# Will this change to a Trainium2 kernel pass its check?

The kernel runs 3 model parts in a row (beit, dsv2, gptneo) on the 8 cores of one Trainium2 chip. It is written with Tile and Bass and kept as a source tree under src/, which a build step joins into one file. The check builds it, runs it in the instruction-level simulator with the race detector on, and compares the outputs with a reference. The source before the change passes.

## The change

~~~diff
--- a/src/beit/stages.py
+++ b/src/beit/stages.py
@@ -60,12 +60,12 @@
         scatter(cc, 0, t.mixr[:], t.mixT[:], "R p (S c) -> S p R c")
         own_rows(k)
         vectors(k)
-        dsv2.tables(k)
-        dsv2.diagonals(k)
+        dsv2.fold_query(k)
         done = {}
         with tc.tile_critical(name="beit_out", done=done):
             nc.sync.wait_ge(s.pe, 1)
-            k.load(done, "beit.wdn", "dsv2.lift")
+            k.load(done, "beit.wdn", "dsv2.wg2")
+            warm(nc, arena, c, 6, 8)
             at = out_proj.project(nc, arena, c, t, s)
             warm(nc, arena, c, 6, 8)
             at = out_proj.norm(nc, arena, c, t, s, at)
@@ -75,14 +75,14 @@
                                  c.cols_a, c.eps6, *[arena.banks[i] for i in (0, 2, 3, 4, 5, 6, 7)]])
         for p, (dst, src) in enumerate(zip(mlp.landing(t), (t.hs0, t.hs1, t.hs2, t.hs3))):
             gather(cc, (1, 2, 13, 14)[p], flat(dst), src[:].rearrange("p k c -> p (k c)"), hold=p == 3)
+        dsv2.tables(k)
         dsv2.fold_own(k)
-        dsv2.fold_query(k)
         gather(cc, 12, k.d.wkv[:], k.d.wkvs[:])
         done = {}
         with tc.tile_critical(name="beit_mlp", done=done):
             nc.sync.wait_ge(s.pe, 1)
             k.load(done, "dsv2.wg0", "dsv2.wg0")
-            warm(nc, arena, c, 6, 3)
+            warm(nc, arena, c, 6, 6)
             at = mlp.up(nc, arena, c, t, s)
             done[(s.pe, at[0])] = [t.wup[:], *[x[:] for x in mlp.landing(t)]]
             at = mlp.down(nc, arena, t, s, at)
--- a/src/common/order.py
+++ b/src/common/order.py
@@ -2,10 +2,10 @@
     "beit.x0", "beit.x1", "beit.x2", "beit.x3", "beit.wq", "beit.wk", "beit.wv", "beit.hank0", "beit.hank1",
     "dsv2.wqr", "beit.wo", "beit.wup",
     "beit.bor", "beit.lsr", "dsv2.cos", "dsv2.sin", "dsv2.grow",
-    "beit.wdn", "dsv2.lift",
+    "beit.wdn", "dsv2.lift", "dsv2.wg2",
     "dsv2.wg0",
-    "gptneo.k0", "gptneo.k1", "dsv2.wo", "dsv2.wu0",
-    "dsv2.wg2", "dsv2.wu2", "dsv2.wg1", "dsv2.wu1", "dsv2.sg1", "dsv2.su1", "dsv2.wd0", "dsv2.wd1", "dsv2.wd2", "dsv2.wd3",
+    "gptneo.k0", "gptneo.k1", "dsv2.wo", "dsv2.wu0", "dsv2.wu2",
+    "dsv2.wg1", "dsv2.wu1", "dsv2.sg1", "dsv2.su1", "dsv2.wd0", "dsv2.wd1", "dsv2.wd2", "dsv2.wd3",
     "gptneo.wq", "gptneo.wk", "gptneo.wv", "gptneo.v0", "gptneo.v1", "gptneo.wo",
 )
 NUMBER = {name: n for n, name in enumerate(ORDER)}
--- a/src/dsv2/plan.py
+++ b/src/dsv2/plan.py
@@ -10,8 +10,8 @@
     "dsv2.wg": ("gate", 0, [128, 16, 880], BF16),
     "dsv2.wu": ("up", 0, [128, 16, 880], BF16),
     "dsv2.wd": ("down", 0, [128, 7, 2048], BF16),
-    "dsv2.diag": ("act", 2048, [128, 16, 128], BF16),
-    "dsv2.down": ("act", 6144, [128, 2, 128], BF16),
+    "dsv2.half": ("act", 2048, [128, 3, 384], F32),
+    "dsv2.halfo": ("act", 2048, [128, 576], F32),
     "dsv2.gown": ("const", 9984, [128, 2], F32),
     "dsv2.qtab": ("const", 3200, [128, 384], F32),
     "dsv2.cs": ("const", 4736, [128, 3, 128], BF16),
--- a/src/dsv2/stages.py
+++ b/src/dsv2/stages.py
@@ -16,6 +16,7 @@
         with tc.tile_critical(name="dsv2_entry", done=done):
             nc.sync.wait_ge(s.pe, 3)
             k.load(done, "gptneo.k0", "dsv2.wu0")
+            warm(nc, arena, c, 4, 8)
             at = latents.norm(nc, arena, c, t, s)
             query.piece(nc, arena, t, 0)
             query.piece(nc, arena, t, 1)
@@ -26,7 +27,7 @@
             done[(s.dve, at[2])] = [arena.banks[3][:]]
             at = query.last_piece(nc, arena, t, s, at)
             settle(done, s, at, [t.wqc, t.latn, t.ktmp, t.krot, t.kcs, t.small, t.hT, t.rall, t.rq, t.qn, t.qr, t.qtab,
-                                 c.eye, c.ones32, c.cols_b, c.eps6, *[arena.banks[i] for i in (1, 2, 4, 7)]])
+                                 c.eye, c.ones, c.ones32, c.cols_b, c.eps6, *[arena.banks[i] for i in (1, 2, 4, 7)]])
         gather(cc, 2, beit.flat(t.lat), t.lsrc[:].rearrange("p k c -> p (k c)"))
         beit.rows(k)
         done = {}
--- a/src/dsv2/start.py
+++ b/src/dsv2/start.py
@@ -3,23 +3,19 @@
 def fold_own(k):
     s, t, done = k.s, k.d, {}
     with k.tc.tile_critical(name="dsv2_fold", done=done):
-        at = weights.fold_own(k.nc, k.arena, k.c, t, s, k.on_dve, (0, 0, 0, 0))
-        settle(done, s, at, [t.gown, t.down, t.wkvo, t.wkvs, k.c.eye, k.c.cols_b, k.arena.banks[3], k.arena.banks[7]])
-def diagonals(k):
-    s, t, done = k.s, k.d, {}
-    with k.tc.tile_critical(name="dsv2_diag", done=done):
-        at = weights.diagonals(k.nc, k.c, t, s)
-        settle(done, s, at, [t.diag, k.c.eye, k.c.cols_b])
+        at = weights.fold_own(k.nc, k.c, t, s, k.on_dve)
+        settle(done, s, at, [t.gown, t.halfo, t.wkvo, t.wkvs, k.c.cols_b])
 def fold_query(k):
     s, t, done = k.s, k.d, {}
     with k.tc.tile_critical(name="dsv2_fold_q", done=done):
-        at = weights.fold_query(k.nc, k.arena, k.c, t, s)
-        settle(done, s, at, [t.diag, t.wqr, t.wqc, *[k.arena.banks[i] for i in (0, 1, 2, 6)]])
+        at = weights.fold_query(k.nc, k.c, t, s)
+        settle(done, s, at, [t.half, t.wqr, t.wqc, k.c.cols_b])
 def tables(k):
     s, t, done = k.s, k.d, {}
     with k.tc.tile_critical(name="dsv2_tables", done=done):
         at = weights.tables(k.nc, k.arena, k.c, t, s, config.SCALE, k.on_dve)
-        settle(done, s, at, [t.cs, t.cst, t.kcs, t.tab, t.town, t.grow, t.gates, t.qtab, k.c.eye, k.c.ones, k.arena.banks[1], k.arena.banks[7]])
+        settle(done, s, at, [t.cs, t.cst, t.kcs, t.tab, t.town, t.grow, t.gates, t.qtab, k.c.eye, k.c.ones,
+                             *[k.arena.banks[i] for i in (1, 6, 7)]])
 def landing(k):
     return [k.d.hT[:, p, :, :, :] for p in range(4)]
 
--- a/src/dsv2/weights.py
+++ b/src/dsv2/weights.py
@@ -2,58 +2,49 @@
 from concourse import mybir
 from src.common.consts import first_column
 from src.common.order import NUMBER
-from src.common.pe import accumulate, empty, turn
+from src.common.pe import turn
+from src.common.warm import warm
 from src.common.sems import RING
 ALU = mybir.AluOpType
 ACT = mybir.ActivationFunctionType
-def diagonals(nc, c, t, s):
+def fold_query(nc, c, t, s):
     g = first_column("dsv2_g_a")
-    for j in range(16):
-        d = nc.scalar.activation(t.diag[:, j, :], c.eye[:], ACT.Copy, scale=c.cols_b[:, g + j:g + j + 1])
-    d.then_inc(s.act, 1)
-    return 0, 1, 0, 0
-def fold_query(nc, arena, c, t, s):
     load = NUMBER["dsv2.wqr"]
-    nc.tensor.wait_ge(s.ring[load % RING], 16 * (load // RING + 1))
+    for engine in (nc.scalar, nc.vector):
+        engine.wait_ge(s.ring[load % RING], 16 * (load // RING + 1))
     for k in range(8):
-        out = arena.bank((0, 2, 1, 6)[k % 4], 384)
-        if k >= 4:
-            nc.tensor.wait_ge((s.act, s.dve)[k % 2], k // 2 - 1)
-        nc.tensor.matmul(out, t.diag[:, k, :], t.wqr[:, k, :], start=True, stop=False)
-        nc.tensor.matmul(out, t.diag[:, 8 + k, :], t.wqr[:, 8 + k, :], start=False, stop=True).then_inc(s.pe, 1)
-        (nc.scalar, nc.vector)[k % 2].wait_ge(s.pe, k + 1)
-        empty(nc, s, k % 2 == 0, t.wqc[:, k, :].rearrange("p (h c) -> p h c", h=2)[:, :, 0:192], out.rearrange("p (h c) -> p h c", h=2))
+        half = t.half[:, k % 3, :]
+        if k >= 3:
+            nc.scalar.wait_ge(s.dve, k - 2)
+        nc.scalar.activation(half, t.wqr[:, k, :], ACT.Copy, scale=c.cols_b[:, g + k:g + k + 1]).then_inc(s.act, 1)
+        nc.vector.wait_ge(s.act, k + 1)
+        nc.vector.scalar_tensor_tensor(t.wqc[:, k, :].rearrange("p (h c) -> p h c", h=2)[:, :, 0:192],
+                                       t.wqr[:, 8 + k, :].rearrange("p (h c) -> p h c", h=2), c.cols_b[:, g + 8 + k:g + 9 + k],
+                                       half.rearrange("p (h c) -> p h c", h=2), ALU.mult, ALU.add).then_inc(s.dve, 1)
     w = t.wqc[:, :, :].rearrange("p k (h c) -> p k h c", h=2)
-    nc.vector.wait_ge(s.act, 4)
-    nc.vector.wait_ge(s.dve, 4)
+    nc.vector.wait_ge(s.dve, 8)
     nc.vector.tensor_copy(w[:, :, :, 192:224], w[:, :, :, 160:192])
     nc.vector.tensor_copy(w[:, :, :, 224:256], w[:, :, :, 128:160]).then_inc(s.dve, 1)
-    return 8, 4, 5, 0
-def fold_own(nc, arena, c, t, s, pid, at):
-    pe, act, dve, pool = at
+    return 0, 8, 9, 0
+def fold_own(nc, c, t, s, pid):
     g = first_column("dsv2_g_a")
     gains = c.cols_b[:, g:g + 16].rearrange("p (n k) -> p n k", n=2)
     nc.vector.tensor_copy(t.gown[:].unsqueeze(2), gains[:, :, bass.ds(pid, 1)]).then_inc(s.dve, 1)
-    nc.vector.wait_ge(s.dve, dve + 1)
-    for n in range(2):
-        last = nc.vector.tensor_scalar(t.down[:, n, :], c.eye[:], t.gown[:, n:n + 1], None, ALU.mult)
-    last.then_inc(s.dve, 1)
-    nc.tensor.wait_ge(s.own, 32)
-    nc.tensor.wait_ge(s.dve, dve + 2)
-    for bank, cols in ((7, slice(0, 512)), (3, slice(512, 576))):
-        out = arena.bank(bank, cols.stop - cols.start)
-        accumulate(nc, out, ((t.down[:, n, :], t.wkvo[:, n, cols]) for n in range(2))).then_inc(s.pe, 1)
-    nc.scalar.wait_ge(s.pe, pe + 1)
-    empty(nc, s, True, t.wkvs[:, 0:512], arena.bank(7))
-    nc.vector.wait_ge(s.pe, pe + 2)
-    empty(nc, s, False, t.wkvs[:, 512:576], arena.bank(3, 64))
-    return pe + 2, act + 1, dve + 3, pool
+    for engine in (nc.scalar, nc.vector):
+        engine.wait_ge(s.own, 32)
+    nc.scalar.wait_ge(s.dve, 1)
+    nc.scalar.activation(t.halfo[:], t.wkvo[:, 0, :], ACT.Copy, scale=t.gown[:, 0:1]).then_inc(s.act, 1)
+    nc.vector.wait_ge(s.dve, 1)
+    nc.vector.wait_ge(s.act, 1)
+    nc.vector.scalar_tensor_tensor(t.wkvs[:], t.wkvo[:, 1, :], t.gown[:, 1:2], t.halfo[:], ALU.mult, ALU.add).then_inc(s.dve, 1)
+    return 0, 1, 2, 0
 def tables(nc, arena, c, t, s, scale, pid):
     for name, engine in (("grow", nc.tensor), ("cos", nc.vector), ("sin", nc.vector)):
         load = NUMBER["dsv2." + name]
         engine.wait_ge(s.ring[load % RING], 16 * (load // RING + 1))
     gates = arena.bank(1, 384)
     nc.tensor.matmul(gates, c.ones[0:1, :], t.grow[:], start=True, stop=True).then_inc(s.pe, 1)
+    warm(nc, arena, c, 6, 3)
     cos, sin = (t.cst[:, n, :].rearrange("p (i c) -> p i c", i=3) for n in range(2))
     nc.vector.tensor_copy(t.cs[:, :, 0:64].rearrange("p i (d c) -> p i d c", d=2), cos.unsqueeze(2).broadcast_to([128, 3, 2, 32]))
     nc.vector.tensor_copy(t.cs[:, :, 96:128], sin)
@@ -62,6 +53,7 @@
     out = arena.bank16(7)
     nc.tensor.wait_ge(s.dve, 1)
     turn(nc, out, (t.cs[:, i, :] for i in range(3)), c.eye).then_inc(s.pe, 1)
+    warm(nc, arena, c, 6, 8)
     nc.vector.wait_ge(s.pe, 1)
     nc.vector.tensor_copy(t.gates[:, 0, :], gates)
     nc.vector.tensor_copy(t.gates[0:64, 1, :], gates[0:64, :])
~~~

## Review

The diff moves dsv2.wg2 forward in the load order. Starting from the hunks in src/dsv2/stages.py: which sections call load, and over which names?

~~~text
$ cat -n src/dsv2/stages.py | sed -n '1,80p'
1	from contextlib import contextmanager
2	from src.beit import stages as beit
3	from src.beit.finish import row_tiles as beit_rows
4	from src.common.counts import Counts, finish
5	from src.common.exchange import EVERY, credit, gather, hold, scatter
6	from src.common.sems import settle
7	from src.common.warm import warm
8	from src.dsv2 import attention as mix
9	from src.dsv2.config import HALVES
10	from src.dsv2 import down as out_sums, experts as hidden, finish as total, latents, lift, out_proj, query
11	from src.gptneo import stages as gptneo
12	def attention(k):
13	    nc, tc, arena, c, s, t = k.nc, k.tc, k.arena, k.c, k.s, k.d
14	    with tc.collective(replica_groups=EVERY, shared_outs=[x[:] for x in (t.lat, t.mix0, t.mix1)], sems=3) as cc:
15	        done = {}
16	        with tc.tile_critical(name="dsv2_entry", done=done):
17	            nc.sync.wait_ge(s.pe, 3)
18	            k.load(done, "gptneo.k0", "dsv2.wu0")
19	            at = latents.norm(nc, arena, c, t, s)
20	            query.piece(nc, arena, t, 0)
21	            query.piece(nc, arena, t, 1)
22	            at = latents.turn(nc, arena, c, t, s, at)
23	            done[(s.dve, at[2])] = [t.lsrc[:], arena.banks[0][:], arena.banks[5][:]]
24	            query.piece(nc, arena, t, 2)
25	            at = query.roots(nc, arena, c, t, s, at)
26	            done[(s.dve, at[2])] = [arena.banks[3][:]]
27	            at = query.last_piece(nc, arena, t, s, at)
28	            settle(done, s, at, [t.wqc, t.latn, t.ktmp, t.krot, t.kcs, t.small, t.hT, t.rall, t.rq, t.qn, t.qr, t.qtab,
29	                                 c.eye, c.ones32, c.cols_b, c.eps6, *[arena.banks[i] for i in (1, 2, 4, 7)]])
30	        gather(cc, 2, beit.flat(t.lat), t.lsrc[:].rearrange("p k c -> p (k c)"))
31	        beit.rows(k)
32	        done = {}
33	        with tc.tile_critical(name="dsv2_mix", done=done):
34	            at = lift.run(nc, arena, c, t, s, k.on_dve)
35	            at, first = mix.run(nc, arena, c, t, s, at)
36	            done[(s.act, first)] = [t.mixs0[:]]
37	            settle(done, s, at, [t.lat, t.latv, t.lift, t.kn, t.v, t.qn, t.qr, t.p, t.pt, t.small, t.mixs1, t.hT, t.resid, t.residg,
38	                                 c.eye, c.mask, c.cols_b, *arena.banks])
39	        for h, (dst, src) in enumerate(((t.mix0, t.mixs0), (t.mix1, t.mixs1))):
40	            gather(cc, h, dst[:], src[:])
41	        for h in range(2):
42	            gptneo.keys(k, h)
43	def experts(k):
44	    nc, tc, arena, c, s, t = k.nc, k.tc, k.arena, k.c, k.s, k.d
45	    with tc.collective(replica_groups=EVERY, shared_outs=[x[:] for x in (t.xg0, t.xg1, t.ssall)], sems=4) as cc:
46	        done = {}
47	        with tc.tile_critical(name="dsv2_out", done=done):
48	            warm(nc, arena, c, 3, 3)
49	            at = out_proj.run(nc, arena, c, t, s)
50	            done.update({(s.dve, 1): [t.xgs0[:]], (s.dve, 2): [t.xgs1[:]], (s.dve, 5): [t.xgs2[:]], (s.dve, 7): [t.x2T[:]]})
51	            settle(done, s, at, [t.wo, t.mix0, t.mix1, t.resid, t.residg, t.sq, t.ssrow, c.ones, c.eye, c.cols_b,
52	                                 *[arena.banks[i] for i in (0, 1, 2, 3, 4)]])
53	        for i, tokens in enumerate(HALVES):
54	            gather(cc, i, t.xg0[:, :, tokens], (t.xgs0, t.xgs1)[i][:])
55	        gather(cc, 2, t.xg1[:], t.xgs2[:])
56	        gather(cc, 3, t.ssall[:], t.ssrow[:], "R p c -> S (R p) c")
57	    done = {}
58	    with tc.tile_critical(name="dsv2_x2rows", done=done):
59	        at = total.residual_rows(nc, arena, c, t, s)
60	        settle(done, s, at, [t.x2T, t.x2n, c.eye32, arena.banks[5], arena.banks[6]])
61	    done = {}
62	    with tc.tile_critical(name="dsv2_up", done=done):
63	        nc.sync.wait_ge(s.pe, 1)
64	        k.load(done, "dsv2.wg2", "gptneo.wo")
65	        warm(nc, arena, c, 7, 8)
66	        at = hidden.up(nc, arena, c, t, s)
67	        settle(done, s, at, [t.xg0, t.xg1, t.wg, t.wu, t.ssall, t.rst, t.rstg, t.gates, t.t1, t.t2, t.sil, t.hid, c.ones, c.eye, c.ones32,
68	                             c.eps6, *[arena.banks[i] for i in (0, 1, 2, 3, 4, 7)]])
69	@contextmanager
70	def sums(k):
71	    t, g = k.d, k.g
72	    land = [t.yall0, t.yall1, t.y16all, t.y1all0, t.y1all1, t.y1all2, g.oall]
73	    with k.tc.collective(replica_groups=EVERY, shared_outs=[x[:] for x in land], sems=9) as cc:
74	        yield cc
75	def last_tokens(k, cc):
76	    nc, arena, s, t = k.nc, k.arena, k.s, k.d
77	    done = {}
78	    with k.tc.tile_critical(name="dsv2_last", done=done):
79	        nc.vector.clobber_nop([nc.vector.lower_ap(x[:]) for x in beit_rows(k.b)])
80	        at = out_sums.last_tokens(nc, arena, t, s, k.pid)
~~~

Line 64 of src/dsv2/stages.py, which the diff leaves alone, still loads from dsv2.wg2 to gptneo.wo, while the new ORDER puts dsv2.wg2 ahead of dsv2.wg0, gptneo.k0 and dsv2.wu0. Where is load defined, and where are the ORDER, NUMBER and RING names used?

~~~text
$ grep -rnE 'def load|\.load\(|NUMBER|ORDER|RING\b' src
src/gptneo/attention.py:2:from src.common.order import NUMBER
src/gptneo/attention.py:3:from src.common.sems import RING
src/gptneo/attention.py:28:    for load in (NUMBER["gptneo.v0"], NUMBER["gptneo.v1"]):
src/gptneo/attention.py:29:        nc.tensor.wait_ge(s.ring[load % RING], 16 * (load // RING + 1))
src/gptneo/weights.py:1:from src.common.order import NUMBER
src/gptneo/weights.py:3:from src.common.sems import RING
src/gptneo/weights.py:6:    load = NUMBER[f"gptneo.k{h}"]
src/gptneo/weights.py:7:    nc.tensor.wait_ge(s.ring[load % RING], 16 * (load // RING + 1))
src/gptneo/out_proj.py:3:from src.common.order import NUMBER
src/gptneo/out_proj.py:5:from src.common.sems import RING
src/gptneo/out_proj.py:11:    load = NUMBER["gptneo.wo"]
src/gptneo/out_proj.py:12:    nc.tensor.wait_ge(s.ring[load % RING], 16 * (load // RING + 1))
src/gptneo/loads.py:3:def loads(t, ins):
src/gptneo/qkv.py:2:from src.common.order import NUMBER
src/gptneo/qkv.py:4:from src.common.sems import RING
src/gptneo/qkv.py:9:    w, load = getattr(t, name), NUMBER["gptneo." + name]
src/gptneo/qkv.py:10:    nc.tensor.wait_ge(s.ring[load % RING], 16 * (load // RING + 1))
src/schedule.py:23:    def load(self, done, first, last, at=0):
src/common/stream.py:1:from src.common.order import NUMBER, ORDER
src/common/stream.py:2:from src.common.sems import RING
src/common/stream.py:4:    numbers = range(NUMBER[first], NUMBER[last] + 1)
src/common/stream.py:6:        dst, src, tensor = loads[ORDER[n]]
src/common/stream.py:7:        if n >= RING:
src/common/stream.py:8:            nc.sync.wait_ge(s.ring[n % RING], 16 * (n // RING))
src/common/stream.py:9:        nc.sync.dma_start(dst, src).then_inc(s.ring[n % RING], 16)
src/common/order.py:1:ORDER = (
src/common/order.py:11:NUMBER = {name: n for n, name in enumerate(ORDER)}
src/common/consts.py:48:def load_columns(nc, c, s, ins):
src/common/consts.py:54:def load_first(nc, c, s, ins):
src/common/sems.py:1:RING = 24
src/common/sems.py:8:        self.ring = [tc.alloc_semaphore(f"ring{i}") for i in range(RING)]
src/beit/stages.py:16:        k.load(done, "beit.x0", "beit.hank1")
src/beit/stages.py:44:        sp = k.load(done, "dsv2.wqr", "dsv2.wqr")
src/beit/stages.py:46:        k.load(done, "beit.wo", "dsv2.grow", sp)
src/beit/stages.py:68:            k.load(done, "beit.wdn", "dsv2.lift")
src/beit/stages.py:84:            k.load(done, "dsv2.wg0", "dsv2.wg0")
src/beit/norm_in.py:3:from src.common.order import NUMBER
src/beit/norm_in.py:4:from src.common.sems import RING
src/beit/norm_in.py:11:    load, var, rstd = NUMBER[f"beit.x{i}"], t.aggr[:, i, 1:2], t.small[:, i:i + 1]
src/beit/norm_in.py:12:    nc.vector.wait_ge(s.ring[load % RING], 16 * (load // RING + 1))
(89 lines in all)
~~~

The grep pointed to src/common/stream.py lines 1 to 9: a load walks a contiguous range of NUMBER and waits on the ring only for numbers of 24 and above. How does the function end, and does anything skip a name that was already loaded or refuse a second issue?

~~~text
$ cat -n src/common/stream.py | sed -n '1,30p'
1	from src.common.order import NUMBER, ORDER
2	from src.common.sems import RING
3	def issue(nc, s, loads, done, first, last, at=0):
4	    numbers = range(NUMBER[first], NUMBER[last] + 1)
5	    for i, n in enumerate(numbers):
6	        dst, src, tensor = loads[ORDER[n]]
7	        if n >= RING:
8	            nc.sync.wait_ge(s.ring[n % RING], 16 * (n // RING))
9	        nc.sync.dma_start(dst, src).then_inc(s.ring[n % RING], 16)
10	        nc.sync.nop().then_inc(s.sp, 1)
11	        done[(s.sp, at + i + 1)] = [tensor[:]]
12	    return at + len(numbers)
13	def own(nc, s, done, pairs, tensor, at):
14	    for dst, src in pairs:
15	        nc.sync.dma_start(dst, src).then_inc(s.own, 16)
16	    nc.sync.nop().then_inc(s.sp, 1)
17	    done[(s.sp, at + 1)] = [tensor[:]]
18	    return at + 1
~~~

The grep also named load at line 23 of src/schedule.py as the caller. Does that wrapper skip repeated names, and in which order do the stages run?

~~~text
$ cat -n src/schedule.py | sed -n '1,60p'
1	from src.beit import stages as beit
2	from src.common import consts, stream
3	from src.common.arena import Arena, Names
4	from src.common.sems import Sems
5	from src.dsv2 import stages as dsv2
6	from src.dsv2 import loads as dsv2_loads
7	from src.dsv2 import plan as dsv2_plan
8	from src.beit import loads as beit_loads
9	from src.beit import plan as beit_plan
10	from src.gptneo import loads as gptneo_loads
11	from src.gptneo import plan as gptneo_plan
12	from src.gptneo import stages as gptneo
13	class Kernel:
14	    def __init__(self, tc, ins, outs):
15	        self.tc, self.nc, self.ins, self.outs = tc, tc.nc, ins, outs
16	        self.arena = Arena(tc.nc)
17	        self.c = Names(self.arena, consts.TABLE)
18	        self.s = Sems(tc)
19	        self.b = Names(self.arena, beit_plan.TABLE)
20	        self.d = Names(self.arena, dsv2_plan.TABLE)
21	        self.g = Names(self.arena, gptneo_plan.TABLE)
22	        self.loads = beit_loads.loads(self.b, ins) | dsv2_loads.loads(self.d, ins) | gptneo_loads.loads(self.g, ins)
23	    def load(self, done, first, last, at=0):
24	        return stream.issue(self.nc, self.s, self.loads, done, first, last, at)
25	    def out(self, dst, src):
26	        self.nc.sync.dma_start(dst, src)
27	def run(tc, ins, outs):
28	    k = Kernel(tc, ins, outs)
29	    beit.start(k)
30	    beit.attention(k)
31	    beit.feed_forward(k)
32	    dsv2.attention(k)
33	    dsv2.experts(k)
34	    with dsv2.sums(k) as cc:
35	        dsv2.last_tokens(k, cc)
36	        dsv2.rows(k, 0)
37	        dsv2.spread(k, cc, 0)
38	        beit.output(k)
39	        dsv2.rows(k, 1)
40	        dsv2.spread(k, cc, 1)
41	        gptneo.begin(k)
42	        credits = dsv2.sent(k, cc, 0)
43	        dsv2.spread(k, cc, 2, credits)
44	        gptneo.attend(k)
45	        dsv2.sent(k, cc, 1)
46	        gptneo.sent(k, cc)
47	        dsv2.last_sum(k, cc)
48	        gptneo.output(k)
~~~

Neither file skips a repeat: issue at src/common/stream.py lines 4 to 11 starts a transfer for each number, so dsv2_up would again issue names standing after dsv2.wg2 in the new ORDER. Hazards: second writes of dsv2.wg0 and dsv2.wu0 against expert readers; stale gptneo.k0, gptneo.k1 and dsv2.wo landings; ring counts met twice; half and halfo memory. What does hidden.up wait for?

~~~text
$ cat -n src/dsv2/experts.py | sed -n '1,75p'
1	from concourse import mybir
2	from src.common.norms import inv_root
3	from src.common.order import NUMBER
4	from src.common.sems import RING
5	from src.dsv2.config import HALVES, HID_TILES
6	ALU = mybir.AluOpType
7	ACT = mybir.ActivationFunctionType
8	def half(nc, arena, t, s, w, name, bank, j, m, tokens=slice(0, 384)):
9	    n = HID_TILES[j]
10	    for part in {0: (f"w{name}0",), 2: (f"w{name}2",), 3: (f"w{name}1",), 5: (f"s{name}1",)}.get(j, ()) if m == 0 else ():
11	        load = NUMBER["dsv2." + part]
12	        nc.tensor.wait_ge(s.ring[load % RING], 16 * (load // RING + 1))
13	    for r in range(8):
14	        mm = nc.tensor.matmul(arena.bank(bank, 384, rows=n)[:, tokens], w[:, 2 * r + m, j * 128:j * 128 + n], (t.xg0, t.xg1)[m][:, r, tokens],
15	                              start=m == 0 and r == 0 and tokens.start == 0, stop=m == 1 and r == 7)
16	    return mm
17	def inverse_root(nc, arena, c, t, s):
18	    ss = arena.bank(4, 384)
19	    nc.tensor.matmul(ss, c.ones32[0:8, :], t.ssall[:], start=True, stop=True).then_inc(s.pe, 1)
20	    nc.scalar.wait_ge(s.pe, 3)
21	    inv_root(nc, s, 0, t.rst[:], ss, c.eps6[:], 1.0 / 2048)
22	    nc.vector.wait_ge(s.act, 2)
23	    for i in range(2):
24	        nc.vector.tensor_tensor(t.rstg[:, i, :], t.rst[:], t.gates[:, i, :], ALU.mult).then_inc(s.dve, 1)
25	def up(nc, arena, c, t, s):
26	    for tokens in HALVES:
27	        for j in range(2):
28	            half(nc, arena, t, s, t.wg, "g", j, j, 0, tokens)
29	            half(nc, arena, t, s, t.wu, "u", 2 + j, j, 0, tokens)
30	    for j, n in enumerate(HID_TILES):
31	        b = j % 2
32	        if j >= 2:
33	            nc.tensor.wait_ge(s.dve, 3 * (j - 2) + 3)
34	            half(nc, arena, t, s, t.wg, "g", b, j, 0)
35	        half(nc, arena, t, s, t.wg, "g", b, j, 1).then_inc(s.pe, 1)
36	        if j >= 2:
37	            nc.tensor.wait_ge(s.dve, 3 * (j - 2) + 4)
38	            half(nc, arena, t, s, t.wu, "u", 2 + b, j, 0)
39	        half(nc, arena, t, s, t.wu, "u", 2 + b, j, 1).then_inc(s.pe, 1)
40	        if j == 0:
41	            inverse_root(nc, arena, c, t, s)
42	        of_gate, of_up = (1, 2) if j == 0 else (2 * j + 2, 2 * j + 3)
43	        t1, t2, sil = t.t1[0:n, b, :], t.t2[0:n, b, :], t.sil[0:n, b, :]
44	        scale = t.rst[0:n, :] if j == 6 else t.rstg[0:n, 1 if j == 5 else 0, :]
45	        nc.vector.wait_ge(s.pe, of_gate)
46	        if j == 0:
47	            nc.vector.wait_ge(s.dve, 2)
48	        nc.vector.tensor_tensor(t1, arena.bank(b, 384, rows=n), t.rst[0:n, :], ALU.mult).then_inc(s.dve, 1)
49	        nc.scalar.wait_ge(s.dve, 3 * j + 3)
50	        nc.scalar.activation(sil, t1, ACT.Silu).then_inc(s.act, 1)
51	        nc.vector.wait_ge(s.pe, of_up)
52	        nc.vector.tensor_tensor(t2, arena.bank(2 + b, 384, rows=n), scale, ALU.mult).then_inc(s.dve, 1)
53	        nc.vector.wait_ge(s.act, j + 3)
54	        nc.vector.wait_ge(s.dve, 3 * j + 4)
55	        nc.vector.tensor_tensor(t.hid[0:n, j, :], t2, sil, ALU.mult).then_inc(s.dve, 1)
56	    return 15, 9, 23, 0
~~~

The names that src/dsv2/experts.py reads need their memory. Starting from the plan hunk of the diff: at which offsets do wg, wu and wo lie, and which dsv2 tiles share bytes with them, half and halfo?

~~~text
$ cat -n src/dsv2/plan.py | sed -n '1,75p'
1	from src.common.arena import BF16, F32
2	TABLE = {
3	    "dsv2.wqr": ("raw", 0, [128, 16, 384], BF16),
4	    "dsv2.wkv": ("raw", 12288, [128, 8, 576], BF16),
5	    "dsv2.wkvo": ("raw", 21504, [128, 2, 576], BF16),
6	    "dsv2.wkvs": ("raw", 23808, [128, 576], BF16),
7	    "dsv2.wqc": ("attn", 0, [128, 8, 512], BF16),
8	    "dsv2.lift": ("attn", 17408, [128, 4, 512], BF16),
9	    "dsv2.wo": ("attn", 21504, [128, 16, 256], BF16),
10	    "dsv2.wg": ("gate", 0, [128, 16, 880], BF16),
11	    "dsv2.wu": ("up", 0, [128, 16, 880], BF16),
12	    "dsv2.wd": ("down", 0, [128, 7, 2048], BF16),
13	    "dsv2.diag": ("act", 2048, [128, 16, 128], BF16),
14	    "dsv2.down": ("act", 6144, [128, 2, 128], BF16),
15	    "dsv2.gown": ("const", 9984, [128, 2], F32),
16	    "dsv2.qtab": ("const", 3200, [128, 384], F32),
17	    "dsv2.cs": ("const", 4736, [128, 3, 128], BF16),
18	    "dsv2.kcs": ("const", 5504, [64, 128], BF16),
19	    "dsv2.cst": ("const", 7296, [128, 2, 96], BF16),
20	    "dsv2.tab": ("const", 7680, [128, 384], BF16),
21	    "dsv2.town": ("const", 8448, [128, 64], BF16),
22	    "dsv2.grow": ("const", 8960, [1, 384], BF16),
23	    "dsv2.gates": ("const", 5760, [128, 2, 384], BF16),
24	    "dsv2.lsrc": ("const", 7296, [128, 5, 64], BF16),
25	    "dsv2.latn": ("const", 7936, [64, 512], BF16),
26	    "dsv2.krot": ("const", 8960, [64, 2, 64], BF16),
27	    "dsv2.ktmp": ("const", 9216, [64, 2, 64], F32),
28	    "dsv2.small": ("const", 9728, [128, 64], F32),
29	    "dsv2.hT": ("attn", 8192, [128, 4, 8, 2, 64], BF16),
30	    "dsv2.rall": ("act", 0, [1, 8, 64], F32),
31	    "dsv2.rq": ("act", 2048, [128, 384], F32),
32	    "dsv2.lat": ("early", 8192, [128, 8, 5, 64], BF16),
33	    "dsv2.mix0": ("early", 13312, [128, 8, 384], BF16),
34	    "dsv2.mix1": ("early", 19456, [128, 8, 384], BF16),
35	    "dsv2.resid": ("early", 25600, [128, 6, 2, 64], BF16),
36	    "dsv2.qn": ("early", 27648, [128, 2, 384], BF16),
37	    "dsv2.qr": ("early", 29184, [128, 2, 384], BF16),
38	    "dsv2.kn": ("early", 30720, [128, 2, 384], BF16),
39	    "dsv2.v": ("early", 32256, [128, 3, 256], BF16),
40	    "dsv2.pt": ("early", 33792, [128, 2, 3, 384], BF16),
41	    "dsv2.p": ("early", 38400, [128, 3, 384], BF16),
42	    "dsv2.latv": ("act", 2048, [128, 4, 384], BF16),
43	    "dsv2.mixs0": ("act", 5120, [128, 384], BF16),
44	    "dsv2.mixs1": ("act", 5888, [128, 384], BF16),
45	    "dsv2.x2T": ("raw", 24576, [128, 2, 384], F32),
46	    "dsv2.residg": ("act", 6656, [128, 2, 384], BF16),
47	    "dsv2.xgs0": ("early", 35328, [128, 192], BF16),
48	    "dsv2.xgs1": ("early", 35712, [128, 192], BF16),
49	    "dsv2.xgs2": ("early", 36096, [128, 384], BF16),
50	    "dsv2.sq": ("early", 36864, [128, 2, 384], BF16),
51	    "dsv2.ssrow": ("early", 38400, [1, 384], F32),
52	    "dsv2.x2n": ("act", 5376, [128, 3, 256], F32),
53	    "dsv2.xg0": ("early", 0, [128, 8, 384], BF16),
54	    "dsv2.xg1": ("early", 6144, [128, 8, 384], BF16),
55	    "dsv2.ssall": ("early", 40960, [8, 384], F32),
56	    "dsv2.rst": ("early", 27648, [128, 384], F32),
57	    "dsv2.rstg": ("early", 29184, [128, 2, 384], F32),
58	    "dsv2.t1": ("early", 32256, [128, 2, 384], F32),
59	    "dsv2.t2": ("early", 35328, [128, 2, 384], F32),
60	    "dsv2.sil": ("early", 38400, [128, 2, 384], BF16),
61	    "dsv2.hid": ("act", 0, [128, 7, 384], BF16),
62	    "dsv2.ysrc0": ("early", 13312, [128, 2048], BF16),
63	    "dsv2.ysrc1": ("early", 17408, [128, 2048], BF16),
64	    "dsv2.ysrc2": ("early", 21504, [128, 2048], BF16),
65	    "dsv2.yall0": ("gate", 0, [128, 8, 256], BF16),
66	    "dsv2.yall1": ("gate", 4096, [128, 8, 256], BF16),
67	    "dsv2.y16all": ("gate", 12288, [128, 8, 256], BF16),
68	    "dsv2.y1all0": ("up", 0, [128, 8, 256], BF16),
69	    "dsv2.y1all1": ("up", 4096, [128, 8, 256], BF16),
70	    "dsv2.y1all2": ("up", 8192, [128, 8, 256], BF16),
71	    "dsv2.four": ("up", 12288, [128, 4, 256], F32),
72	    "dsv2.y16s": ("gate", 22016, [128, 16, 16], BF16),
73	    "dsv2.y1n0": ("gate", 25088, [128, 256], BF16),
74	    "dsv2.y1n1": ("gate", 25600, [128, 256], BF16),
75	    "dsv2.y1n2": ("gate", 26112, [128, 256], BF16),
~~~

The schedule lines build Names from an Arena and each table. Which lines of src/common/arena.py decide how a name becomes memory, and does an access through a name check which tensor currently owns the bytes?

~~~text
$ grep -rnE . src/common/arena.py
1:from concourse import mybir
2:BF16, F32 = mybir.dt.bfloat16, mybir.dt.float32
3:P = 128
4:BASE, END = 16640, 229344
5:REGIONS = {
6:    "const": (0, 10752),
7:    "gate": (10752, 28160),
8:    "up": (38912, 28160),
9:    "down": (67072, 28672),
10:    "attn": (95744, 29696),
11:    "raw": (125440, 30720),
12:    "early": (156160, 42496),
13:    "act": (198656, 13984),
14:}
15:assert all(a + n <= END - BASE for a, n in REGIONS.values())
16:class Arena:
17:    def __init__(self, nc):
18:        self.nc = nc
19:        slab = nc.alloc_sbuf_tensor("arena", [P, END - BASE - 64], mybir.dt.uint8)
20:        assert slab is not None
21:        self.banks = [nc.alloc_psum_tensor(f"bank{i}", [P, 512], F32) for i in range(8)]
22:    def place(self, name, region, at, shape, dtype=BF16):
23:        first, room = REGIONS[region]
24:        size = (2 if dtype == BF16 else 4)
25:        for n in shape[1:]:
26:            size *= n
27:        assert at % 32 == 0 and at + size <= room, f"{name}: {at} + {size} bytes in {region} of {room}"
28:        return self.nc.alloc_sbuf_tensor_at(name, list(shape), dtype, offset=BASE + first + at)
29:    def bank(self, i, cols=512, rows=P):
30:        return self.banks[i][0:rows, 0:cols]
31:    def bank16(self, i):
32:        return self.banks[i][:, :].bitcast(BF16)
33:class Names:
34:    def __init__(self, arena, table):
35:        for name, (region, at, shape, dtype) in table.items():
36:            setattr(self, name.split(".")[1], arena.place(name, region, at, shape, dtype))
~~~

src/dsv2/experts.py lines 10 to 12 show each part guarded by a wait for a fixed count, which a first load already meets, so a repeated write of wg or wu is unguarded by it; the Arena places names at fixed bytes and does not check ownership. Which tensors and bytes does each dsv2 load write?

~~~text
$ grep -rnE . src/dsv2/loads.py
1:import concourse.bass as bass
2:from src.dsv2.config import SPLIT
3:def tiles(ap):
4:    return ap.rearrange("(k p) n -> p k n", p=128)
5:def loads(t, ins):
6:    out = {"dsv2.wqr": (t.wqr[:], tiles(ins["dsv2_w_q"][:, :]), t.wqr),
7:           "dsv2.lift": (t.lift[:], tiles(ins["dsv2_w_lift"][:, :]), t.lift),
8:           "dsv2.wo": (t.wo[:], tiles(ins["dsv2_w_o"][:, :]), t.wo)}
9:    for w, name, a, b in ((t.wg, "g", "dsv2_w_gate", "dsv2_w_sg"), (t.wu, "u", "dsv2_w_up", "dsv2_w_su")):
10:        expert = tiles(ins[a][0, :, :])
11:        for part, cols in (("0", slice(0, SPLIT[0])), ("2", slice(*SPLIT)), ("1", slice(SPLIT[1], 704))):
12:            out[f"dsv2.w{name}{part}"] = (w[:, :, cols], expert[:, :, cols], w)
13:        out[f"dsv2.s{name}1"] = (w[:, :, 704:880], tiles(ins[b][:, :]), w)
14:    down, shared = ins["dsv2_w_down"], ins["dsv2_w_sd"]
15:    out["dsv2.wd0"] = (t.wd[:, 0:5, :], tiles(down[0, 0:640, :]), t.wd)
16:    out["dsv2.wd1"] = (t.wd[0:64, 5, :], down[0, 640:704, :], t.wd)
17:    out["dsv2.wd2"] = (t.wd[64:128, 5, :], shared[0:64, :], t.wd)
18:    out["dsv2.wd3"] = (t.wd[0:112, 6, :], shared[64:176, :], t.wd)
19:    for n, name in enumerate(("cos", "sin")):
20:        out["dsv2." + name] = (t.cst[:, n, :], ins["dsv2_" + name][:, :].rearrange("(p i) c -> p (i c)", i=3), t.cst)
21:    out["dsv2.grow"] = (t.grow[:], ins["dsv2_gates"][:, 0].unsqueeze(0), t.grow)
22:    return out
23:def own_tiles(t, ins, pid):
24:    for n in range(2):
25:        yield t.wkvo[:, n, :], ins["dsv2_w_kv"][bass.ds(pid * 128 + 1024 * n, 128), :]
~~~

The repeated range also holds names of the gptneo table, and dsv2.wg2 moves forward into a time when beit tiles live. Which beit or gptneo tiles are placed in gate, up, attn and act?

~~~text
$ grep -rnE '\("(gate|up|attn|act|raw)",' src
src/gptneo/norm.py:27:    nc.scalar.wait_ge(*h.mark("act", nc.scalar.activation(t.rst[:], arena.bank(6, 16), ACT.Ln, bias=c.eps5[:], scale=1.0 / 2048)))
src/gptneo/norm.py:28:    return h.mark("act", nc.scalar.activation(t.rst[:], t.rst[:], ACT.Exp, scale=-0.5))
src/gptneo/plan.py:3:    "gptneo.kp": ("raw", 0, [128, 2, 16, 128], BF16),
src/gptneo/plan.py:4:    "gptneo.vp": ("raw", 8192, [128, 2, 16, 128], BF16),
src/gptneo/plan.py:5:    "gptneo.wq": ("raw", 16384, [128, 16, 256], BF16),
src/gptneo/plan.py:6:    "gptneo.wk": ("attn", 0, [128, 16, 256], BF16),
src/gptneo/plan.py:7:    "gptneo.wv": ("attn", 8192, [128, 16, 256], BF16),
src/gptneo/plan.py:8:    "gptneo.wo": ("attn", 16384, [128, 2, 2048], BF16),
src/gptneo/plan.py:9:    "gptneo.oall": ("gate", 16384, [128, 8, 256], BF16),
src/gptneo/plan.py:10:    "gptneo.xT": ("up", 20480, [128, 16, 16], BF16),
src/gptneo/plan.py:11:    "gptneo.cen": ("up", 20992, [128, 16, 16], F32),
src/gptneo/plan.py:12:    "gptneo.sq": ("up", 22016, [128, 16, 16], BF16),
src/gptneo/plan.py:13:    "gptneo.hg": ("up", 23040, [128, 16, 17], BF16),
src/gptneo/plan.py:14:    "gptneo.rst": ("up", 23584, [128, 16], F32),
src/gptneo/plan.py:15:    "gptneo.qf": ("up", 23808, [128, 32], F32),
src/gptneo/plan.py:16:    "gptneo.qb": ("up", 23936, [128, 32], BF16),
src/gptneo/plan.py:17:    "gptneo.vn": ("up", 24000, [128, 32], F32),
src/gptneo/plan.py:18:    "gptneo.prod": ("up", 24128, [128, 32], F32),
src/gptneo/plan.py:19:    "gptneo.sT": ("up", 24256, [128, 32], F32),
src/gptneo/plan.py:20:    "gptneo.pT": ("up", 24384, [128, 32], BF16),
src/gptneo/plan.py:21:    "gptneo.mix": ("up", 24448, [128, 32], BF16),
src/gptneo/plan.py:22:    "gptneo.small": ("up", 24512, [32, 16], F32),
src/gptneo/plan.py:23:    "gptneo.diag": ("up", 24576, [32, 32], F32),
src/gptneo/plan.py:24:    "gptneo.p": ("up", 24704, [32, 128], BF16),
src/gptneo/plan.py:25:    "gptneo.os": ("up", 24960, [128, 16, 16], BF16),
src/gptneo/plan.py:26:    "gptneo.xb": ("up", 25472, [128, 16, 16], F32),
src/gptneo/plan.py:27:    "gptneo.o": ("up", 26496, [128, 2, 128], BF16),
src/gptneo/plan.py:28:    "gptneo.pe": ("up", 27008, [32, 129], F32),
src/gptneo/plan.py:29:    "gptneo.kn": ("up", 27552, [128, 32], F32),
src/gptneo/attention.py:22:    nc.vector.wait_ge(*h.mark("act", nc.scalar.activation(t.pe[:], sc, ACT.Exp, bias=m[:, 0:1], accum_out=m[:, 1:2])))
src/beit/plan.py:18:    "beit.p": ("act", 2048, [128, 3, 512], BF16),
src/beit/plan.py:21:    "beit.lsa": ("up", 1024, [128, 512], BF16),
src/beit/plan.py:22:    "beit.bor": ("up", 2048, [1, 1024], BF16),
src/beit/plan.py:23:    "beit.lsr": ("up", 4096, [1, 1024], BF16),
src/beit/plan.py:24:    "beit.hs0": ("act", 8192, [128, 2, 64], BF16),
src/beit/plan.py:25:    "beit.hs1": ("act", 8448, [128, 2, 64], BF16),
src/beit/plan.py:26:    "beit.hs2": ("act", 8704, [128, 2, 64], BF16),
src/beit/plan.py:27:    "beit.hs3": ("act", 8960, [128, 2, 64], BF16),
src/beit/plan.py:28:    "beit.x1bT": ("act", 9216, [128, 8, 64], F32),
src/beit/plan.py:29:    "beit.hall0": ("up", 10240, [128, 8, 2, 64], BF16),
(96 lines in all)
~~~

The unguarded repeat would be judged by the detector. Where do the docs define how races on memory and on semaphores are reported?

~~~text
$ grep -rnE '[Rr]ace (condition|detect)|[Ss]emaphore.{0,30}[Rr]ac|[Rr]ace.{0,30}semaphore|data race|race_detect' docs
(library or docs, not printed)
~~~

dsv2 loads lines 9 to 12 give wg0, wg2 and wu0 as column ranges of the live tiles wg and wu; the placement list was cut off within the beit lines, after beit.hall0. The docs lines did not define the semaphore verdict. Which lib/concourse lines define race kinds?

~~~text
$ grep -rnE '(Semaphore|Sem|Data|Memory)\w*Race|Race\w*(Error|Condition)|semaphore race|racy|unordered.{0,40}(increment|wait)' lib/concourse
(library or docs, not printed)
~~~

The library grep pointed to lib/concourse/race_detector.pyi lines 41 to 44, where a semaphore race is a kind of race condition; its criterion was not shown. Before the repeated loads comes the earlier hazard: fold_query now runs before beit_out, and dsv2.wg2 is loaded within it. Which beit tiles lie in gate, attn and act 2048 to 6656 by then?

~~~text
$ cat -n src/beit/plan.py | sed -n '1,60p'
1	from src.common.arena import BF16, F32
2	TABLE = {
3	    "beit.wq": ("early", 0, [128, 8, 128], BF16),
4	    "beit.wk": ("early", 2048, [128, 8, 128], BF16),
5	    "beit.wv": ("early", 4096, [128, 8, 128], BF16),
6	    "beit.wo": ("early", 6144, [128, 8, 1024], BF16),
7	    "beit.wup": ("early", 22528, [128, 8, 512], BF16),
8	    "beit.wdn": ("early", 30720, [128, 4, 1024], BF16),
9	    "beit.hank": ("early", 38912, [128, 2, 896], BF16),
10	    "beit.x": ("down", 0, [128, 4, 1024], BF16),
11	    "beit.h": ("down", 8192, [128, 4, 1024], BF16),
12	    "beit.hT": ("down", 16384, [128, 8, 512], BF16),
13	    "beit.qT": ("down", 24576, [128, 512], BF16),
14	    "beit.kT": ("down", 25600, [128, 512], BF16),
15	    "beit.v": ("down", 26624, [128, 4, 128], BF16),
16	    "beit.mixT": ("down", 27648, [128, 512], BF16),
17	    "beit.pt": ("down", 8192, [128, 2, 4, 512], BF16),
18	    "beit.p": ("act", 2048, [128, 3, 512], BF16),
19	    "beit.x1": ("down", 16384, [128, 512], F32),
20	    "beit.hn": ("down", 18432, [128, 512], BF16),
21	    "beit.lsa": ("up", 1024, [128, 512], BF16),
22	    "beit.bor": ("up", 2048, [1, 1024], BF16),
23	    "beit.lsr": ("up", 4096, [1, 1024], BF16),
24	    "beit.hs0": ("act", 8192, [128, 2, 64], BF16),
25	    "beit.hs1": ("act", 8448, [128, 2, 64], BF16),
26	    "beit.hs2": ("act", 8704, [128, 2, 64], BF16),
27	    "beit.hs3": ("act", 8960, [128, 2, 64], BF16),
28	    "beit.x1bT": ("act", 9216, [128, 8, 64], F32),
29	    "beit.hall0": ("up", 10240, [128, 8, 2, 64], BF16),
30	    "beit.hall1": ("up", 12288, [128, 8, 2, 64], BF16),
31	    "beit.hall2": ("up", 14336, [128, 8, 2, 64], BF16),
32	    "beit.hall3": ("up", 16384, [128, 8, 2, 64], BF16),
33	    "beit.yall0": ("up", 18432, [128, 8, 2, 64], BF16),
34	    "beit.yall1": ("up", 20480, [128, 8, 2, 64], BF16),
35	    "beit.yall2": ("up", 22528, [128, 8, 2, 64], BF16),
36	    "beit.yall3": ("up", 24576, [128, 8, 2, 64], BF16),
37	    "beit.mixr": ("up", 26624, [128, 8, 64], BF16),
38	    "beit.ysrc0": ("down", 8192, [128, 8, 2, 64], BF16),
39	    "beit.ysrc1": ("down", 10240, [128, 8, 2, 64], BF16),
40	    "beit.ysrc2": ("down", 12288, [128, 8, 2, 64], BF16),
41	    "beit.ysrc3": ("down", 14336, [128, 8, 2, 64], BF16),
42	    "beit.hid": ("down", 24576, [128, 4, 512], BF16),
43	    "beit.y0p0": ("act", 8192, [128, 2, 64], BF16),
44	    "beit.y0p1": ("act", 8448, [128, 2, 64], BF16),
45	    "beit.y0p2": ("act", 8704, [128, 2, 64], BF16),
46	    "beit.y0p3": ("act", 8960, [128, 2, 64], BF16),
47	    "beit.yrow0": ("act", 8448, [128, 1024], BF16),
48	    "beit.yrow1": ("act", 10496, [128, 1024], BF16),
49	    "beit.yrow2": ("raw", 27648, [128, 1024], BF16),
50	    "beit.yrow3": ("const", 7296, [128, 1024], BF16),
51	    "beit.sq": ("act", 6656, [128, 8, 64], BF16),
52	    "beit.rinv": ("act", 7680, [128, 64], F32),
53	    "beit.sel": ("act", 7168, [128, 4, 64], BF16),
54	    "beit.stats": ("act", 13312, [128, 4, 2, 6], F32),
55	    "beit.aggr": ("act", 13504, [128, 4, 2], F32),
56	    "beit.small": ("act", 13568, [128, 64], F32),
57	    "beit.gb": ("act", 13856, [128, 2, 8], F32),
58	    "beit.bls": ("act", 13824, [128, 8], F32),
59	}
~~~

beit/plan.py printed whole: it has no gate or attn tile; in act from 2048, beit.p ends at 5120 and beit.sq starts at 6656, where half (2048 plus 3*384*4) ends, so half meets beit.p and its order rests on Tile, whose lines were not read. The repeated range in dsv2_up weighs most. Does the check report a data race there?

## Verdict

1. The change moves dsv2.wg2 ahead of dsv2.wg0 in ORDER, loads it in beit_out, takes the folds off PE, and changes where fold_query and tables are called.
2. Before, the load at src/dsv2/stages.py:64, dsv2.wg2 to gptneo.wo, began after dsv2.wu0, so each name was issued once. The diff leaves line 64 alone. The range now also covers dsv2.wg0, gptneo.k0, gptneo.k1, dsv2.wo and dsv2.wu0; issue (src/common/stream.py:4-9) skips nothing, so they and wg2 are written again.
3. Readers in src/dsv2/experts.py:10-12 wait for counts that the first loads meet. SP waits for s.pe 1 (line 63), given by the first gate half at experts.py:35. Matmuls for j = 1 (line 35, m = 1) and up halves (line 39) follow and read wg and wu columns while SP rewrites wg2, wg0 and wu0. For numbers of 24 and above SP waits for ring counts, not for PE. Equal bytes do not help.
4. The wait for wg2 at j = 2 can also meet a second increment: a semaphore race is possible, but the matmuls for j = 1 stand ahead of it on PE.
5. Gate and attn hold no beit tile in beit/plan.py. Half shares act bytes with beit.p; order rests on Tile, open, likely safe. The warm calls, the new fold counts and the place of gptneo.k0 were not opened: open, weighed lower.

Forecast: data race.

## The check

~~~text
tile_stack_beit_dsv2_gptneo.py: 47 modules, 1758 lines
E   concourse.bass_interp.WorkerRaceCondition: Worker process crashed during simulation: 1 (exit code 1), 2 (exit code 1), 3 (exit code 1), 4 (exit code 1), 5 (exit code 1), 6 (exit code 1), 7 (exit code 1), 8 (exit code 1)
E   Worker 1 raised bass_rust.RaceCondition: Single-core race (core 0)
E   READ(timed_kernel/dsv2.wg_171) without proper synchronization with prior op WRITE(timed_kernel/dsv2.wg_171) that updates ring19 to 32, but this READ only waited on ring19 >= 16. The prior op is SDMA packets on HWDGE queue of SP (qSPDynamicHW) engines 0,1,2,3,4,5,6,7,8,9,10,11,12,13,14,15 (#27 on engine 0).
E   Prior Instruction I-1735 :  SP DMACopy wait:S[sp]>=22 out=[dt.bfloat16@timed_kernel/dsv2.wg_171_set+256:[[14080, 128], [880, 16], [1, 128]]] in=[dt.bfloat16@dsv2_w_gate_set+256:[[704, 128], [90112, 16], [1, 128]]] queue=qSPDynamicHW mode=Copy oob_is_err=True cce_op=AluOpType.bypass single_packet=False ant_dge_precooked=True  update:S[ring19]+=16 layer=timed_kernel
E   Current Instruction I-1930 :  PE Matmult wait:S[ring19]>=16 out=[dt.float32@bank0_set:[[512, 128], [1, 384]]] in=[dt.bfloat16@timed_kernel/dsv2.xg0_214_set:[[3072, 128], [1, 384]], dt.bfloat16@timed_kernel/dsv2.wg_171_set+256:[[14080, 128], [1, 128]]] start_tensor_calc=True stop_tensor_calc=False tile_size=(128, 128) tile_position=(0, 0)  layer=timed_kernel
E   Prior WRITE AP: PhysicalAccessPattern(ap=[[14080, 128], [880, 16], [1, 128]], offset=256, dtype=dt.bfloat16, dynamic_ap_info=None, memref='timed_kernel/dsv2.wg_171', memsetref='timed_kernel/dsv2.wg_171_set', shape_register=None, bass_ap=None)
E   Current READ AP: PhysicalAccessPattern(ap=[[14080, 128], [1, 128]], offset=256, dtype=dt.bfloat16, dynamic_ap_info=None, memref='timed_kernel/dsv2.wg_171', memsetref='timed_kernel/dsv2.wg_171_set', shape_register=None, bass_ap=None)
E   Shadow view of prior WRITE:501
E   Shadow view of current READ:1410
E   Prior Instruction Traceback:
E     File "test_sim_stack_beit_dsv2_gptneo.py", line 1161, in test_tile_stack_beit_dsv2_gptneo
E       _rtest()
E     File "test_sim_stack_beit_dsv2_gptneo.py", line 867, in test_tile_stack_beit_dsv2_gptneo
E       _ret = tile_stack_beit_dsv2_gptneo_kernel(tc, ins, outs)
E     File "src/main.py:6, in tile_stack_beit_dsv2_gptneo_kernel
E       schedule__run(tc, ins, outs)
E     File "src/schedule.py:33, in schedule__run
E       dsv2_stages__experts(k)
E     File "src/dsv2/stages.py:65, in dsv2_stages__experts
E       k.load(done, "dsv2.wg2", "gptneo.wo")
E     File "src/schedule.py:24, in load
E       return common_stream__issue(self.nc, self.s, self.loads, done, first, last, at)
E     File "src/common/stream.py:9, in common_stream__issue
E       nc.sync.dma_start(dst, src).then_inc(s.ring[n % common_sems__RING], 16)
E   Current Instruction Traceback:
E     File "test_sim_stack_beit_dsv2_gptneo.py", line 1161, in test_tile_stack_beit_dsv2_gptneo
E       _rtest()
E     File "test_sim_stack_beit_dsv2_gptneo.py", line 867, in test_tile_stack_beit_dsv2_gptneo
E       _ret = tile_stack_beit_dsv2_gptneo_kernel(tc, ins, outs)
E     File "src/main.py:6, in tile_stack_beit_dsv2_gptneo_kernel
E       schedule__run(tc, ins, outs)
E     File "src/schedule.py:33, in schedule__run
E       dsv2_stages__experts(k)
E     File "src/dsv2/stages.py:67, in dsv2_stages__experts
E       at = dsv2_experts__up(nc, arena, c, t, s)
E     File "src/dsv2/experts.py:34, in dsv2_experts__up
E       dsv2_experts__half(nc, arena, t, s, t.wg, "g", b, j, 0)
E     File "src/dsv2/experts.py:14, in dsv2_experts__half
E       mm = nc.tensor.matmul(arena.bank(bank, 384, rows=n)[:, tokens], w[:, 2 * r + m, j * 128:j * 128 + n], (t.xg0, t.xg1)[m][:, r, tokens],
E   caused by RuntimeError: in instruction I-1930: OpDebugInfo(OpDebugInfoData { op_name: None, tensorizer_id: None, filename: Some("tile_stack_beit_dsv2_gptneo.py"), lineno: Some(1003), bass_funcname: Some("dsv2_experts__half"), kernel_name: Some("test_tile_stack_beit_dsv2_gptneo:timed_kernel"), 
E   (The other workers' errors are in this exception's `raised`, and on stderr.)
1 failed
~~~

## Finding the cause

The check reports a data race on dsv2.wg: the SP copy made by the load at src/dsv2/stages.py line 65 raises ring19 to 32, while the PE read at experts.py line 34 waited only for 16. The half, warm and fold hazards stay open. Does starting the range at dsv2.wu2 clear the race, and does anything else then fail?

The message names a READ of dsv2.wg by the PE matmul of src/dsv2/experts.py:14, called from line 34, which waited for ring19 >= 16, against an SP copy into the same columns from offset 256 that raises ring19 to 32. The copy comes from src/dsv2/stages.py:65, which loads dsv2.wg2 to gptneo.wo. In the new ORDER dsv2.wg2 is number 19, and beit_out has already loaded it, raising ring19 to 16. The range at line 65 loads it a second time, together with dsv2.wg0, gptneo.k0, gptneo.k1, dsv2.wo and dsv2.wu0, all standing between it and dsv2.wu2. The wait for 16 is met by the first load and so does not cover the second. The change to src/common/order.py set this off, with line 65 left as it was. The first name not yet loaded there is dsv2.wu2.

~~~diff
--- a/src/dsv2/stages.py
+++ b/src/dsv2/stages.py
@@ -62,7 +62,7 @@
     done = {}
     with tc.tile_critical(name="dsv2_up", done=done):
         nc.sync.wait_ge(s.pe, 1)
-        k.load(done, "dsv2.wg2", "gptneo.wo")
+        k.load(done, "dsv2.wu2", "gptneo.wo")
         warm(nc, arena, c, 7, 8)
         at = hidden.up(nc, arena, c, t, s)
         settle(done, s, at, [t.xg0, t.xg1, t.wg, t.wu, t.ssall, t.rst, t.rstg, t.gates, t.t1, t.t2, t.sil, t.hid, c.ones, c.eye, c.ones32,
~~~

Each name of ORDER from beit.wdn on is issued once: beit_out ends at dsv2.wg2, beit_mlp takes dsv2.wg0, dsv2_entry ends at dsv2.wu0 and dsv2_up starts at dsv2.wu2. The race on dsv2.wg should go, and the kernel likely passes; the folds and warm calls remain unread risks.

~~~text
tile_stack_beit_dsv2_gptneo.py: 47 modules, 1758 lines
Relative error of output 0 in the simulator: 3.510e-03
Relative error of output 1 in the simulator: 5.937e-03
Relative error of output 2 in the simulator: 6.653e-03
1 passed
~~~

## Why

The new ORDER in src/common/order.py puts dsv2.wg2 directly after dsv2.lift, and beit_out loads it, but the range in dsv2_up still began at dsv2.wg2. Since issue in src/common/stream.py copies every number of a range, dsv2.wg2 was copied a second time, raising ring19 to 32. The PE matmul called from src/dsv2/experts.py:34 waited only for ring19 >= 16, the first copy's count, and the check raised RaceCondition. Starting the range at dsv2.wu2 was the one edit, and the kernel then passed. The runs do not isolate the other repeated copies, such as dsv2.wg0, which the same edit removed.

In these runs, the kernel held where the range in dsv2_up began at the name right after dsv2.wu0 in ORDER, and failed where it began at an earlier name, already loaded.

Read before the verdict: src/dsv2/stages.py:1-80, src/common/stream.py:1-30, src/schedule.py:1-60, src/dsv2/experts.py:1-75, src/dsv2/plan.py:1-75, src/beit/plan.py:1-60.
